# Will this change to a Trainium2 kernel pass its check?

The kernel runs 3 model parts in a row (loftr, wavlm, wan) on the 8 cores of one Trainium2 chip. It is written with Tile and Bass and kept as a source tree under src/, which a build step joins into one file. The check builds it, runs it in the instruction-level simulator with the race detector on, and compares the outputs with a reference. The source before the change passes.

## The change

~~~diff
--- a/src/loftr/front.py
+++ b/src/loftr/front.py
@@ -16,7 +16,7 @@
     s.at["percore"] = s.load(k["percore"][:, :], ins["percore"][bass.ds(me * 128, 128), :], k["percore"])
     for name in ("k", "v", "q"):
         s.tiles(("l", name), t["l_w" + name], ins["loftr_w_" + name])
-        if name == "q":
+        if name == "k":
             s.at["table"] = s.load(k["table"][:, :], ins["table"][:, 128:], k["table"])
     for lane, vectors in ((s.rows, (("g_a", 0), ("b_a", 6))), (s.small, (("g_m", 12), ("b_m", 18)))):
         for name, row in vectors:
--- a/src/schedule.py
+++ b/src/schedule.py
@@ -74,9 +74,6 @@
     wan.spread(h, k, n)
     wan.fold(h, n, range(0, 3))
     wan.keep_warm(h, k, 14)
-    x.after(w["w_xg1"][:, :, :, :])
-    x.gather((n["n_kv2g"][:, :, :, :, :].rearrange("p r t a c -> p r (t a c)"), flat3(n["n_kvs2"][:, :, :, :].rearrange("p t a c -> p t (a c)"))),
-             stream="quiet")
     with s.block(h, "stream_mod", gate=w["w_xg1"]):
         wan_loads.mod_columns(h, s, n, ins, 1)
     wavlm.feed_forward(h, k, w)
@@ -92,10 +89,7 @@
     x.gather((flat(n["n_ng"]), flat3(n["n_wn"])))
     wan.modulation(h, k, n, 1)
     x.gather((n["n_modg1"][:, :].rearrange("p (r c) -> p r c", r=8), n["n_msend1"][:, :]))
-    wan.normal_keys(h, k, n)
-    x.settle("quiet")
-    wan.turn_keys(h, k, n)
-    wan.keep_warm(h, k, 4)
+    wan.keep_warm(h, k, 8)
     with s.block(h, "stream_cq1", gate=n["n_ng"]):
         wan_loads.square(s, n, ins, "cq", range(1, 3))
         wan_loads.square(s, n, ins, "o", range(0, 2))
@@ -107,6 +101,9 @@
         wan_loads.square(s, n, ins, "o", range(2, 4))
     wan.self_attention(h, k, n)
     x.scatter((flat(n["n_recv"]), flat(n["n_send"])))
+    x.gather((n["n_kv2g"][:, :, :, :, :].rearrange("p r t a c -> p r (t a c)"), flat3(n["n_kvs2"][:, :, :, :].rearrange("p t a c -> p t (a c)"))),
+             stream="quiet")
+    x.settle("quiet")
     wan.keep_warm(h, k, 14)
     wan.spread_rest(h, n)
     wan.zeros(h, n)
--- a/src/wan/layer.py
+++ b/src/wan/layer.py
@@ -25,17 +25,6 @@
         h.pe.holds(*_names(t, "mem", "memT"), k["ident"], *h.bank[0:3])
         h.act.holds(t["n_memT"], h.bank[1])
         h.dve.holds(t["n_memT"], h.bank[0], h.bank[2])
-def normal_keys(h, k, t):
-    with h.section("wan_normal_keys"):
-        crosskv.normal_keys(h, k, t)
-        h.act.holds(*_names(t, "kv2g", "junk", "r2"))
-        h.dve.holds(*_names(t, "kv2g", "r2"))
-def turn_keys(h, k, t):
-    with h.section("wan_turn_keys"):
-        crosskv.turn_keys(h, k, t, h.bank[0:3])
-        h.pe.holds(t["n_kv2g"], k["ident"], *h.bank[0:3])
-        h.act.holds(*_names(t, "gg", "k2T"), h.bank[1])
-        h.dve.holds(*_names(t, "gg", "k2T"), k["vecs2"], h.bank[0], h.bank[2])
 def spread(h, k, t):
     with h.section("wan_spread"):
         mod.slot_bias(h, k, t, h.bank[5], mod.spread(h, t, 0))
@@ -94,15 +83,17 @@
 def token_stages(h, k, t, w):
     with h.section("wan_tokens"):
         x2b = tokens.output(h, k, t, w["w_y"][:, :, :])
-        q = tokens.queries(h, k, t, x2b)
-        cmix = tokens.cross(h, k, t, q)
+        crosskv.normal_keys(h, k, t)
+        tokens.queries(h, k, t, x2b)
+        crosskv.turn_keys(h, k, t, [h.bank[i] for i in (3, 4, 2)])
+        cmix = tokens.cross(h, k, t)
         x3b = tokens.cross_output(h, k, t, cmix)
         tokens.second_norm(h, k, t, x3b)
         h.table(GELU)
         h.pe.holds(*_names(t, "mixB", "bias", "x2b", "sq", "q2p", "k2T", "p2", "pT2", "kv2g", "cmix", "wco0", "wco1", "wco2", "wco3", "x3b"))
         h.pe.holds(k["pick64"], k["ones"], k["ident"], *h.bank)
-        h.act.holds(*_names(t, "x2", "x2b", "sq", "rs", "p2", "neg", "tot", "pT2", "cmix", "x3", "x3b", "c", "n", "mods"), *h.bank)
-        h.dve.holds(*_names(t, "mixB", "x2", "mods", "q2p", "rs", "neg", "tot", "p2", "pT2", "cmix", "x3", "c", "n"), w["w_y"], *h.bank)
+        h.act.holds(*_names(t, "x2", "x2b", "sq", "rs", "p2", "neg", "tot", "pT2", "cmix", "x3", "x3b", "c", "n", "mods", "kv2g", "junk", "r2", "gg", "k2T"), *h.bank)
+        h.dve.holds(*_names(t, "mixB", "x2", "mods", "q2p", "rs", "neg", "tot", "p2", "pT2", "cmix", "x3", "c", "n", "kv2g", "gg", "r2", "k2T"), w["w_y"], k["vecs2"], *h.bank)
 def feed_forward(h, k, t):
     with h.section("wan_ffn"):
         bias = k["vecs2"][:, B_UP : B_UP + 5]
--- a/src/wan/tokens.py
+++ b/src/wan/tokens.py
@@ -56,7 +56,6 @@
             kk = 6 * b + i
             ins = nc.tensor.matmul(total, lhsT=k["ones"][:, :], rhs=t["n_sq"][:, kk, :], start=kk == 0, stop=kk == KT - 1)
     act.wait(pe, pe.up(ins))
-    filler(h, k, h.bank[3])(4)
     scale = norms.rsqrt(h, t["n_rs"][:, :], total, 1.0 / D, EPS, factor=math.log(SCALE))
     dve.wait(act, scale)
     rs = t["n_rs"][:, :].unsqueeze(1).unsqueeze(1).to_broadcast([128, 3, 2, N])
@@ -64,10 +63,11 @@
         out = t["n_q2p"][:, 3 * b : 3 * b + 3, 0:4:3, :]
         ins = nc.vector.tensor_tensor(out, bank[:, 0:384].rearrange("p (a e n) -> p a e n", e=2, n=N), rs, ALU.mult)
     return dve.up(ins)
-def cross(h, k, t, q):
+def cross(h, k, t):
     have = []
     nc, pe, act, dve = h.nc, h.pe, h.act, h.dve
-    pe.wait(dve, q)
+    pe.wait(dve, dve.n)
+    pe.wait(act, act.n)
     def score(pair, out):
         for hh in range(2):
             ins = nc.tensor.matmul(
~~~

## Review

The change moves the gather of n_kv2g behind the scatter, folds the key sections into wan_tokens and moves the table load to the first pass of a loop. This reading of src/schedule.py is to show the old place of the moved n_kv2g gather.

~~~text
$ cat -n src/schedule.py | sed -n '1,80p'
1	from src.common import consts
2	from src.common.arena import Arena, BF16
3	from src.common.exchange import ROWS, Exchange
4	from src.common.lanes import Hands, Lane
5	from src.common.root import Rows
6	from src.common.stream import Stream
7	from src.loftr import front as loftr_front
8	from src.loftr import layer as loftr
9	from src.loftr import plan as loftr_plan
10	from src.loftr.config import NA, NB
11	from src.wan import layer as wan
12	from src.wan import loads as wan_loads
13	from src.wan import plan as wan_plan
14	from src.wavlm import layer as wavlm
15	from src.wavlm import plan as wavlm_plan
16	from src.wavlm import qkv as wavlm_loads
17	from src.wavlm.exchange import window
18	def flat(t, pattern="p a b c -> p a (b c)"):
19	    return t[:, :, :, :].rearrange(pattern)
20	def flat3(t):
21	    return t[:, :, :].rearrange("p a b -> p (a b)")
22	def run(tc, ins, outs):
23	    nc = tc.nc
24	    arena = Arena(nc)
25	    h = Hands(tc)
26	    s = Stream(tc)
27	    x = Exchange(tc)
28	    s.small, s.rows, s.late, s.bias = (Lane(tc, None, n) for n in ("small", "rows", "late", "bias"))
29	    k = arena.plan(consts.ROWS)
30	    l, w, n = arena.plan(loftr_plan.ROWS), arena.plan(wavlm_plan.ROWS), arena.plan(wan_plan.ROWS)
31	    ins = {name: v[:] for name, v in ins.items()}
32	    ins["table"] = nc.inline_tensor(consts.table_data(), name="table_in")[:, :]
33	    ins["percore"] = nc.inline_tensor(consts.per_core_data().reshape(8 * 128, consts.PER_CORE), name="percore_in")[:, :]
34	    y0, y1 = Rows(nc, "y0_all", NA + NB, BF16), Rows(nc, "y1_all", NA, BF16)
35	    loftr.opening(h, s, k, l, ins)
36	    with s.block(h, "stream_loftr", small=[s.late]):
37	        wan_loads.mem_rows(s, n, ins)
38	        wan_loads.cross_columns(s, n, ins)
39	        wan_loads.bias_rows(s.late, nc.sync, n, ins)
40	    wavlm.zeros(h, k, w)
41	    x.scatter((l["l_got"][:, :], l["l_send"][:, :]), pattern=ROWS)
42	    with s.block(h, "stream_loftr_o", gate=l["l_got"]):
43	        loftr_front.later_loads(s, l, ins, ("o",))
44	    loftr.queries(h, k, l)
45	    loftr.prefix(h, k, l)
46	    x.scatter((l["l_pab"][:, :], l["l_pre"][:, :]), pattern=ROWS)
47	    loftr.inside(h, k, l)
48	    wan.mem_columns(h, k, n)
49	    with s.block(h, "stream_wavlm", gate=l["l_pab"], small=[s.late, s.bias]):
50	        loftr_front.later_loads(s, l, ins, ("mup", "mdown"))
51	        wavlm_loads.bias_loads(s.bias, nc.sync, w, ins)
52	        wavlm_loads.loads(s, w, ins, ("k", "v", "q"))
53	        wavlm_loads.small_loads(h, s.late, nc.sync, k, w, ins)
54	        wan_loads.vector_rows(h, s.late, nc.sync, k["rows2"], ins)
55	    loftr.closing(h, k, l, n)
56	    loftr.feed_forward(h, k, l)
57	    wavlm.project(h, s, k, w, l["l_y"], l["l_y"][:, :, 0:NA])
58	    window(x, w)
59	    loftr.rows_out(h, k, l)
60	    wan.keep_warm(h, k, 16)
61	    with s.block(h, "stream_raw", gate=w["w_vn"], small=[s.late]):
62	        wavlm_loads.loads(s, w, ins, ("o",))
63	        wan_loads.mod_columns(h, s, n, ins, 0)
64	        wavlm_loads.ffn_loads(s, w, ins)
65	        wan_loads.slot_columns(h, s, n, ins)
66	        wan_loads.late_small(h, s.late, nc.sync, n, ins)
67	    wavlm.attention(h, k, w)
68	    wavlm.vector_table(h, k, w)
69	    wan.cond(h, k, n)
70	    wan.modulation(h, k, n, 0)
71	    x.gather((n["n_modg0"][:, :].rearrange("p (r c) -> p r c", r=8), n["n_msend0"][:, :]))
72	    wavlm.close_attention(h, k, w, l["l_y"], l["l_y"][:, :, 0:NA])
73	    x.gather(*((flat(w[f"w_xg{c}"]), flat3(w[f"w_nb{c}"])) for c in range(2)))
74	    wan.spread(h, k, n)
75	    wan.fold(h, n, range(0, 3))
76	    wan.keep_warm(h, k, 14)
77	    x.after(w["w_xg1"][:, :, :, :])
78	    x.gather((n["n_kv2g"][:, :, :, :, :].rearrange("p r t a c -> p r (t a c)"), flat3(n["n_kvs2"][:, :, :, :].rearrange("p t a c -> p t (a c)"))),
79	             stream="quiet")
80	    with s.block(h, "stream_mod", gate=w["w_xg1"]):
~~~

The lines put the old n_kv2g gather at lines 77 to 79, on stream quiet after w_xg1. This reading of the rest of src/schedule.py is to show what runs between there and the scatter of n_send.

~~~text
$ cat -n src/schedule.py | sed -n '80,150p'
80	    with s.block(h, "stream_mod", gate=w["w_xg1"]):
81	        wan_loads.mod_columns(h, s, n, ins, 1)
82	    wavlm.feed_forward(h, k, w)
83	    x.scatter(*((flat(w[f"w_parts{c}"]), flat(w[f"w_part{c}"])) for c in range(2)))
84	    wan.rope_tables(h, k, n)
85	    wan.fold(h, n, range(3, 6))
86	    wan.keep_warm(h, k, 8)
87	    with s.block(h, "stream_cq3", gate=w["w_parts1"]):
88	        wan_loads.square(s, n, ins, "cq", range(3, 4))
89	        wan_loads.square(s, n, ins, "cq", range(0, 1))
90	    wavlm.finish(h, k, w)
91	    wan.input_norm(h, k, n, w)
92	    x.gather((flat(n["n_ng"]), flat3(n["n_wn"])))
93	    wan.modulation(h, k, n, 1)
94	    x.gather((n["n_modg1"][:, :].rearrange("p (r c) -> p r c", r=8), n["n_msend1"][:, :]))
95	    wan.normal_keys(h, k, n)
96	    x.settle("quiet")
97	    wan.turn_keys(h, k, n)
98	    wan.keep_warm(h, k, 4)
99	    with s.block(h, "stream_cq1", gate=n["n_ng"]):
100	        wan_loads.square(s, n, ins, "cq", range(1, 3))
101	        wan_loads.square(s, n, ins, "o", range(0, 2))
102	    wan.queries_keys(h, k, n)
103	    x.gather((n["n_sg"][:, :], n["n_srow"][:, :]), pattern="R p f -> S (R p) f")
104	    wan.values_rope(h, k, n)
105	    wan.keep_warm(h, k, 6, bank=5)
106	    with s.block(h, "stream_co", gate=n["n_sg"]):
107	        wan_loads.square(s, n, ins, "o", range(2, 4))
108	    wan.self_attention(h, k, n)
109	    x.scatter((flat(n["n_recv"]), flat(n["n_send"])))
110	    wan.keep_warm(h, k, 14)
111	    wan.spread_rest(h, n)
112	    wan.zeros(h, n)
113	    wavlm.rows_out(h, k, w)
114	    with s.block(h, "stream_last", gate=n["n_recv"]):
115	        wan_loads.square(s, n, ins, "co", range(0, 4))
116	    wan.token_stages(h, k, n, w)
117	    with s.block(h, "stream_ffn", small=[s.bias]):
118	        wan_loads.feed_forward(s, n, ins)
119	        for rows in (y0, y1):
120	            rows.clear(s.bias, nc.sync, n["n_zero"])
121	    x.gather(*((flat(n[f"n_hg{c}"]), flat3(n[f"n_h3{c}"])) for c in range(4)))
122	    x.after(n["n_hg3"][:, :, :, :])
123	    y0.send(x, l["l_ynat"])
124	    y1.send(x, w["w_ynat"])
125	    gate = nc.sync.keepalive_nop([nc.sync.lower_ap(n["n_hg3"][:, :, :, :])])
126	    with tc.issue_after(gate.ins):
127	        y0.store(nc.sync, outs[0][0 : 8 * NA, :], 0, NA)
128	        y0.store(nc.sync, outs[0][8 * NA :, :], NA, NB)
129	        y1.store(nc.sync, outs[1][:, :])
130	    wan.keep_warm(h, k, 12)
131	    x.settle_all()
132	    wan.feed_forward(h, k, n)
133	    x.scatter(*((flat(n[f"n_parts{c}"]), flat(n[f"n_part{c}"])) for c in range(4)))
134	    wan.finish(h, k, n)
135	    yall = [n[f"n_yall{b}"] for b in range(2)]
136	    x.direct([y[:, :, :] for y in yall], lambda rank: [(y[:, rank, :], n[f"n_ynat{b}"][:, :]) for b, y in enumerate(yall)],
137	             lambda rank: [0], "root")
138	    x.settle_all()
139	    for b, y in enumerate(yall):
140	        dst = outs[2][:, b * 768 : b * 768 + 768].rearrange("(r p) f -> p r f", p=NA)
141	        (nc.sync, nc.scalar)[b].dma_start(out=dst, in_=y[:, :, :])
~~~

Lines 80 to 109 put sections and the scatter of n_send between both places. Hazards to work out: overlapping bytes of later-living tiles, the settle count, the wait on q that cross now replaces by one on dve.n. How does src/common/exchange.py count and settle a stream?

~~~text
$ cat -n src/common/exchange.py | sed -n '1,60p'
1	from contextlib import ExitStack
2	from src.common.direct import send_all
3	ALL = [list(range(8))]
4	RING = 8
5	STREAMS = 3
6	GATHER, SCATTER, ROWS = "R p f -> S p R f", "R p S f -> S p R f", "R (S p) f -> S (R p) f"
7	class Exchange:
8	    def __init__(self, tc):
9	        self.tc, self.last, self.open, self.taken, self.turn = tc, None, {}, 0, 0
10	    def settle_all(self):
11	        for stream in list(self.open):
12	            self.settle(stream)
13	    def settle(self, stream):
14	        if stream in self.open:
15	            cc, slot, count, sources, _ = self.open.pop(stream)
16	            cc.wait_inc(slot, count, acquire_for_writing=sources, block_collective=True)
17	    def _take(self, slots, stream):
18	        self.settle(stream)
19	        self.taken += slots
20	        for other in [o for o, sends in self.open.items() if self.taken - sends[-1] > RING]:
21	            self.settle(other)
22	    def _sends(self, pairs, stream=None, **how):
23	        tc = self.tc
24	        if stream is None:
25	            stream = self.turn % STREAMS
26	            self.turn += 1
27	        with ExitStack() as stack:
28	            if self.last is not None:
29	                stack.enter_context(tc.issue_after(self.last))
30	            self._take(len(pairs) + 1, stream)
31	            outs = [dst for dst, _ in pairs]
32	            cc = stack.enter_context(tc.collective(replica_groups=ALL, shared_outs=outs, sems=len(pairs) + 1, stream=stream))
33	            *slots, sent = cc.sems
34	            incs = [
35	                cc.remote_dma_broadcast_einops(dst, src, remote_sem=got, local_sem=sent, **how)
36	                for got, (dst, src) in zip(slots, pairs)
37	            ]
38	            for got, inc, (dst, _) in zip(slots, incs, pairs):
39	                cc.wait_inc(got, inc, acquire=[dst])
40	            own = tc.nc.gpsimd.remote_dma_broadcast_local_sem_inc * len(pairs)
41	            self.open[stream] = (cc, sent, own, [src for _, src in pairs], self.taken - len(pairs) - 1)
42	            self.last = cc.last_trigger.ins
43	    def gather(self, *pairs, pattern=GATHER, stream=None):
44	        self._sends(pairs, stream=stream, repeat=pattern)
45	    def scatter(self, *pairs, pattern=SCATTER):
46	        self._sends(pairs, rearrange=pattern)
47	    def after(self, arrived):
48	        pool = self.tc.nc.gpsimd
49	        with self.tc.issue_after(self.last):
50	            gate = pool.keepalive_nop([pool.lower_ap(arrived)])
51	        self.last = gate.ins
52	    def direct(self, outs, parcels, targets, stream):
53	        tc = self.tc
54	        with ExitStack() as stack:
55	            if self.last is not None:
56	                stack.enter_context(tc.issue_after(self.last))
57	            self._take(len(outs) + 1, stream)
58	            cc = stack.enter_context(tc.collective(
59	                replica_groups=ALL, shared_outs=outs, sems=len(outs) + 1, stream=stream, alternate_barrier_sems=True))
60	            send_all(tc, cc, parcels, targets, outs)
~~~

src/common/exchange.py lines 13 to 20 and 38 to 42 answer it: settle waits on the sent slot of an open stream, and each arrival has its own slot. Which byte ranges does src/wan/plan.py give n_kv2g, n_kvs2, n_k2T, n_gg, n_r2 and n_junk?

~~~text
$ cat -n src/wan/plan.py | sed -n '1,78p'
1	from src.common.arena import BF16, F32
2	ROWS = [
3	    ("n_wmod0", [128, 12, 384], BF16, "W1", 36864),
4	    ("n_wmod1", [128, 12, 768], BF16, "W1", 46080),
5	    *((f"n_wo{q}", [128, 3, 1536], BF16, "W1", 9216 * q) for q in range(4)),
6	    *((f"n_wcq{q}", [128, 3, 1536], BF16, "W1", 36864 + 9216 * q) for q in range(4)),
7	    *((f"n_wco{q}", [128, 3, 1536], BF16, "W2", 9216 * q) for q in range(4)),
8	    ("n_wup", [128, 12, 560], BF16, "W1", 0),
9	    ("n_wdown", [112, 5, 1536], BF16, "W1", 13440),
10	    *((f"n_hg{c}", [128, 8, 3, 64], BF16, "W1", 36864 + 3072 * c) for c in range(4)),
11	    *((f"n_part{c}", [128, 8, 3, 64], BF16, "W1", 49152 + 3072 * c) for c in range(4)),
12	    *((f"n_parts{c}", [128, 8, 3, 64], BF16, "W1", 61440 + 3072 * c) for c in range(4)),
13	    ("n_raw", [128, 12, 3, 256], BF16, "W1", 0),
14	    ("n_wckv", [128, 12, 384], BF16, "WM", 18432),
15	    ("n_wf", [128, 6, 6, 128], BF16, "WF", 0),
16	    ("n_mem", [128, 2, 1536], BF16, "W2", 36864),
17	    ("n_memT", [128, 12, 256], BF16, "W2", 27648),
18	    ("n_junk", [128, 1536], BF16, "AC", 33472),
19	    ("n_junk32", [128, 2, 3, 128], F32, "W2", 30720),
20	    ("n_kvs2", [128, 2, 2, 192], BF16, "WM", 12288),
21	    ("n_kv2g", [128, 8, 2, 2, 192], BF16, "WM", 0),
22	    ("n_k2T", [128, 12, 256], BF16, "WM", 12288),
23	    ("n_modg0", [128, 24], F32, "CK", 15456),
24	    ("n_modg1", [128, 48], F32, "CK", 15552),
25	    ("n_mods", [128, 72], F32, "CK", 15744),
26	    ("n_sc", [128, 12], BF16, "CK", 16032),
27	    ("n_mod0", [128, 12], BF16, "CK", 16064),
28	    ("n_bslot", [128, 8], F32, "CK", 16096),
29	    ("n_btmp", [128, 6], F32, "CK", 16320),
30	    ("n_msend0", [128, 3], F32, "CK", 16160),
31	    ("n_msend1", [128, 6], F32, "CK", 16192),
32	    ("n_gg", [128, 12], F32, "CK", 16224),
33	    ("n_r2", [128, 2], F32, "CK", 16288),
34	    ("n_bias", [12, 4, 128], BF16, "CK", 7264),
35	    ("n_bckv", [1, 384], BF16, "CK", 5152),
36	    ("n_wn", [128, 6, 64], BF16, "AC", 29888),
37	    ("n_ng", [128, 8, 6, 64], BF16, "W2", 18432),
38	    ("n_csn", [128, 12, 64], BF16, "W1", 64512),
39	    ("n_dup", [128, 12, 128], BF16, "W2", 24576),
40	    ("n_cs", [128, 2, 768], BF16, "WM", 24576),
41	    ("n_kq", [128, 1792], BF16, "AC", 0),
42	    ("n_rot", [128, 1792], BF16, "AC", 3584),
43	    ("n_sqr", [128, 2, 512], BF16, "AC", 7168),
44	    ("n_t1", [128, 2, 512], BF16, "AC", 9216),
45	    ("n_t2", [128, 2, 512], BF16, "AC", 33472),
46	    ("n_rk", [128, 512], F32, "AC", 11264),
47	    ("n_p", [128, 3, 512], BF16, "AC", 13312),
48	    ("n_v", [128, 4, 256], BF16, "AC", 16384),
49	    ("n_pT", [128, 4, 768], BF16, "WM", 18432),
50	    ("n_srow", [1, 1024], BF16, "AC", 25280),
51	    ("n_sg", [8, 1024], BF16, "AC", 31424),
52	    ("n_neg", [128, 6], F32, "AC", 23296),
53	    ("n_tot", [128, 6], F32, "AC", 23328),
54	    ("n_rq", [128, 6], F32, "AC", 23360),
55	    ("n_send", [128, 8, 2, 64], BF16, "AC", 18432),
56	    ("n_recv", [128, 8, 2, 64], BF16, "AC", 20480),
57	    ("n_mixB", [128, 4, 64], BF16, "AC", 22784),
58	    ("n_x2", [128, 12, 64], F32, "W2", 36864),
59	    ("n_x2b", [128, 12, 64], BF16, "W2", 39936),
60	    ("n_x3", [128, 12, 64], F32, "W2", 41472),
61	    ("n_x3b", [128, 12, 64], BF16, "W2", 44544),
62	    ("n_q2p", [128, 6, 4, 64], BF16, "AC", 0),
63	    ("n_p2", [128, 6, 256], BF16, "AC", 3072),
64	    ("n_pT2", [128, 12, 128], BF16, "AC", 6144),
65	    ("n_cmix", [128, 12, 64], BF16, "AC", 9216),
66	    ("n_c", [128, 12, 64], F32, "AC", 10752),
67	    ("n_sq", [128, 12, 64], BF16, "AC", 13824),
68	    ("n_n", [128, 12, 64], BF16, "AC", 15360),
69	    *((f"n_h3{c}", [128, 3, 64], BF16, "AC", 16896 + 384 * c) for c in range(4)),
70	    ("n_rs", [128, 64], F32, "AC", 22528),
71	    ("n_hid", [112, 5, 512], BF16, "WM", 18432),
72	    ("n_y", [128, 12, 64], BF16, "AC", 0),
73	    ("n_zero", [128, 768], BF16, "AC", 33472),
74	    ("n_ynat0", [64, 768], BF16, "AC", 3072),
75	    ("n_ynat1", [64, 768], BF16, "AC", 4608),
76	    ("n_yall0", [64, 8, 768], BF16, "WM", 0),
77	    ("n_yall1", [64, 8, 768], BF16, "AC", 6144),
78	]
~~~

src/wan/plan.py lines 18 and 73 put n_junk and n_zero both at AC 33472, and lines 20 and 22 put n_kvs2 and n_k2T both at WM 12288. Who writes and reads n_zero, n_junk and junk32 across src/, and in which files?

~~~text
$ grep -rnE 'n_zero|n_junk|"zero"|"junk|33472|w_ynat|l_ynat' src
src/wan/layer.py:31:        h.act.holds(*_names(t, "kv2g", "junk", "r2"))
src/wan/layer.py:51:        h.act.holds(*_names(t, "raw", "mods", "junk32"))
src/wan/layer.py:52:        h.dve.holds(*_names(t, "raw", "mods", "wf", "junk32"))
src/wan/layer.py:90:    with h.section("wan_zeros"):
src/wan/layer.py:91:        h.nc.gpsimd.memset(t["n_zero"][:, :], 0.0)
src/wan/layer.py:93:        h.pool.holds(t["n_q2p"], t["n_zero"])
src/wan/crosskv.py:45:        junk = t["n_junk"][:, :].rearrange("p (r c) -> p r c", r=8)
src/wan/plan.py:18:    ("n_junk", [128, 1536], BF16, "AC", 33472),
src/wan/plan.py:19:    ("n_junk32", [128, 2, 3, 128], F32, "W2", 30720),
src/wan/plan.py:45:    ("n_t2", [128, 2, 512], BF16, "AC", 33472),
src/wan/plan.py:73:    ("n_zero", [128, 768], BF16, "AC", 33472),
src/wan/mod.py:66:            tmp = t["n_junk32"][:, slot, :, :]
src/wavlm/layer.py:59:        h.act.holds(t["w_ynat"], h.bank[3])
src/wavlm/close.py:44:    act.up(nc.scalar.copy(t["w_ynat"][:, :], view))
src/wavlm/plan.py:36:    ("w_ynat", [64, 768], BF16, "AC", 28352),
src/schedule.py:120:            rows.clear(s.bias, nc.sync, n["n_zero"])
src/schedule.py:123:    y0.send(x, l["l_ynat"])
src/schedule.py:124:    y1.send(x, w["w_ynat"])
src/loftr/layer.py:87:        h.act.holds(t["l_ynat"], h.bank[1])
src/loftr/close.py:48:    return act.up(nc.scalar.copy(t["l_ynat"][:, :], view))
src/loftr/plan.py:37:    ("l_ynat", [80, 768], BF16, "AC", 23744),
~~~

src/wan/layer.py line 91 clears n_zero and src/schedule.py line 120 reads it, while src/wan/crosskv.py line 45 takes n_junk at the same offset. What does normal_keys write to n_junk, on which engine, and which counts do normal_keys and turn_keys wait for?

~~~text
$ cat -n src/wan/crosskv.py | sed -n '1,74p'
1	import math
2	from concourse import mybir
3	from src.common import norms
4	from src.wan.config import D, EPS, G_CK, G_CQ
5	ALU, ACT = mybir.AluOpType, mybir.ActivationFunctionType
6	BF16 = mybir.dt.bfloat16
7	def turn_mem(h, k, t, banks):
8	    nc, pe, act, dve = h.nc, h.pe, h.act, h.dve
9	    for b, bank in enumerate(banks):
10	        view = bank[:, :].bitcast(BF16)
11	        for i in range(4):
12	            for tt in range(2):
13	                at = i * 256 + tt * 128
14	                src = t["n_mem"][:, tt, (b * 4 + i) * 128 : (b * 4 + i) * 128 + 128]
15	                ins = nc.tensor.transpose(view[:, at : at + 128], src, k["ident"][:, :])
16	        turned = pe.up(ins)
17	        lane, copy = (act, nc.scalar.copy) if b % 2 else (dve, nc.vector.tensor_copy)
18	        lane.wait(pe, turned)
19	        have = lane.up(copy(t["n_memT"][:, b * 4 : b * 4 + 4, :], view.rearrange("p (k r) -> p k r", r=256)))
20	        pe.wait(lane, have)
21	def project(h, k, t, banks):
22	    nc, pe = h.nc, h.pe
23	    counts = []
24	    for tt, bank in enumerate(banks):
25	        out = bank[:, 0:384]
26	        nc.tensor.matmul(out, lhsT=k["ones"][0:1, :], rhs=t["n_bckv"][0:1, :], start=True, stop=False)
27	        for kk in range(12):
28	            ins = nc.tensor.matmul(out, lhsT=t["n_memT"][:, kk, tt * 128 : tt * 128 + 128], rhs=t["n_wckv"][:, kk, :], start=False, stop=kk == 11)
29	        counts.append(pe.up(ins))
30	    return counts
31	def store(h, t, banks, counts):
32	    nc, act, dve = h.nc, h.act, h.dve
33	    for tt, bank in enumerate(banks):
34	        lane, copy = (act, nc.scalar.copy) if tt else (dve, nc.vector.tensor_copy)
35	        lane.wait(h.pe, counts[tt])
36	        lane.holds(t["n_kvs2"], at=lane.up(copy(t["n_kvs2"][:, tt, :, :], bank[:, 0:384].rearrange("p (a c) -> p a c", a=2))))
37	def pieces(head):
38	    core, at = divmod(head * 128, 192)
39	    return [(core, at, 128, 0)] if at <= 64 else [(core, at, 64, 0), (core + 1, 0, 64, 64)]
40	def _rows(t, tt):
41	    return t["n_kv2g"][:, :, tt, 0, :]
42	def normal_keys(h, k, t):
43	    nc, act, dve = h.nc, h.act, h.dve
44	    for tt in range(2):
45	        junk = t["n_junk"][:, :].rearrange("p (r c) -> p r c", r=8)
46	        act.then(nc.scalar.activation(junk, _rows(t, tt), ACT.Square, accum_out=t["n_r2"][:, tt : tt + 1]))
47	    dve.wait(act, norms.rsqrt(h, t["n_r2"][:, :], t["n_r2"][:, :], 1.0 / D, EPS))
48	    for tt in range(2):
49	        ins = nc.vector.tensor_scalar(_rows(t, tt), _rows(t, tt), t["n_r2"][:, tt : tt + 1], None, ALU.mult)
50	    dve.up(ins)
51	def turn_keys(h, k, t, banks):
52	    nc, pe, act, dve = h.nc, h.pe, h.act, h.dve
53	    vecs = k["vecs2"]
54	    act.wait(dve, dve.up(nc.vector.tensor_tensor(t["n_gg"][:, :], vecs[:, G_CQ : G_CQ + 12], vecs[:, G_CK : G_CK + 12], ALU.mult)))
55	    dve.wait(dve, dve.n)
56	    for b, bank in enumerate(banks):
57	        view = bank[:, :].bitcast(BF16)
58	        for i in range(4):
59	            head = b * 4 + i
60	            for tt in range(2):
61	                for core, c, width, row in pieces(head):
62	                    out = view[row : row + width, i * 256 + tt * 128 : i * 256 + tt * 128 + 128]
63	                    ins = nc.tensor.transpose(out, _rows(t, tt)[:, core, c : c + width], k["ident"][:, :])
64	        turned = pe.up(ins)
65	        lane = act if b % 2 else dve
66	        lane.wait(pe, turned)
67	        for i in range(4):
68	            head = b * 4 + i
69	            out, src, g = t["n_k2T"][:, head, :], view[:, i * 256 : i * 256 + 256], t["n_gg"][:, head : head + 1]
70	            if lane is act:
71	                ins = nc.scalar.activation(out, src, ACT.Copy, scale=g)
72	            else:
73	                ins = nc.vector.tensor_scalar(out, src, g, None, ALU.mult)
74	        lane.up(ins)
~~~

Lines 44 to 46 of src/wan/crosskv.py answer the first part: the activation writes 1536 columns of n_junk, on the bytes of n_zero; waits stand at lines 46, 47, 54, 55 and 66. What do wan_zeros and wan_tokens declare in src/wan/layer.py, and which section follows?

~~~text
$ cat -n src/wan/layer.py | sed -n '80,126p'
80	        h.act.holds(t["n_v"], *h.bank[6:8])
81	        h.dve.holds(*_names(t, "v", "kq", "cs", "t1", "t2", "rot"), *h.bank[0:4], *h.bank[6:8])
82	def self_attention(h, k, t):
83	    with h.section("wan_selfatt"):
84	        keys, rq = selfatt.scales(h, k, t)
85	        selfatt.attention(h, k, t, keys, rq)
86	        h.pe.holds(*_names(t, "sg", "rot", "p", "v", "pT"), k["ones"], k["ident"], *h.bank)
87	        h.act.holds(*_names(t, "rk", "rq", "p", "neg", "tot", "pT", "send", "bslot"), *h.bank)
88	        h.dve.holds(*_names(t, "rk", "rq", "rot", "p", "neg", "tot", "pT", "send", "bslot"), k["percore"], *h.bank)
89	def zeros(h, t):
90	    with h.section("wan_zeros"):
91	        h.nc.gpsimd.memset(t["n_zero"][:, :], 0.0)
92	        h.pool.up(h.nc.gpsimd.memset(t["n_q2p"][:, :, 1:3, :], 0.0))
93	        h.pool.holds(t["n_q2p"], t["n_zero"])
94	def token_stages(h, k, t, w):
95	    with h.section("wan_tokens"):
96	        x2b = tokens.output(h, k, t, w["w_y"][:, :, :])
97	        q = tokens.queries(h, k, t, x2b)
98	        cmix = tokens.cross(h, k, t, q)
99	        x3b = tokens.cross_output(h, k, t, cmix)
100	        tokens.second_norm(h, k, t, x3b)
101	        h.table(GELU)
102	        h.pe.holds(*_names(t, "mixB", "bias", "x2b", "sq", "q2p", "k2T", "p2", "pT2", "kv2g", "cmix", "wco0", "wco1", "wco2", "wco3", "x3b"))
103	        h.pe.holds(k["pick64"], k["ones"], k["ident"], *h.bank)
104	        h.act.holds(*_names(t, "x2", "x2b", "sq", "rs", "p2", "neg", "tot", "pT2", "cmix", "x3", "x3b", "c", "n", "mods"), *h.bank)
105	        h.dve.holds(*_names(t, "mixB", "x2", "mods", "q2p", "rs", "neg", "tot", "p2", "pT2", "cmix", "x3", "c", "n"), w["w_y"], *h.bank)
106	def feed_forward(h, k, t):
107	    with h.section("wan_ffn"):
108	        bias = k["vecs2"][:, B_UP : B_UP + 5]
109	        x = _names(t, *(f"hg{c}" for c in range(4)))
110	        have = ffn.up(h, x=x, w=t["n_wup"], bias=bias, hid=t["n_hid"], tiles=UP_TILES, rows=UP_ROWS, banks=h.bank)
111	        h.pool.wait(h.act, have[0])
112	        for b in range(2):
113	            ins = h.nc.gpsimd.memset(t[f"n_yall{b}"][:, :, :], 0.0)
114	        h.pool.up(ins)
115	        h.pool.holds(*_names(t, "yall0", "yall1"))
116	        part = _names(t, *(f"part{c}" for c in range(4)))
117	        ffn.down(h, hid=t["n_hid"], w=t["n_wdown"], part=part, tiles=UP_TILES, rows=UP_ROWS, banks=h.bank, have=have, reuse=UP_TILES)
118	        h.pe.holds(*x, *_names(t, "wup", "wdown", "hid"), *h.bank)
119	        h.act.holds(t["n_hid"], k["vecs2"], *h.bank)
120	        h.dve.holds(*h.bank)
121	def finish(h, k, t):
122	    with h.section("wan_finish"):
123	        close.finish(h, k, t)
124	        h.pe.holds(*_names(t, "parts0", "parts1", "parts2", "parts3", "bias", "y"), k["pick64"], k["ident"], *h.bank[0:4])
125	        h.act.holds(*_names(t, "x2", "y"), *h.bank[0:4])
126	        h.dve.holds(*_names(t, "x2", "x3", "mods"), *h.bank[0:4])
~~~

Lines 90 to 93 of src/wan/layer.py clear n_zero on gpsimd, lines 94 to 105 follow in wan_tokens, and the ffn section comes next; none of these lines writes n_zero again. How does src/common/root.py use n_zero in clear?

~~~text
$ cat -n src/common/root.py | sed -n '1,14p'
1	class Rows:
2	    def __init__(self, nc, name, rows, dtype):
3	        self.nc, self.rows = nc, rows
4	        self.all = nc.dram_tensor(name, [8, rows, 768], dtype)
5	    def clear(self, lane, engine, zero):
6	        dst = self.all[:, :, :].rearrange("r p f -> (r p f)").rearrange("(a b f) -> a b f", a=128, f=768)
7	        src = zero[:, :].unsqueeze(1).to_broadcast([128, self.rows * 8 // 128, 768])
8	        lane.up(engine.dma_start(out=dst, in_=src), 16)
9	        lane.holds(self.all, zero)
10	    def send(self, x, src):
11	        x.direct([self.all[:, :, :]], lambda rank: [(self.all[rank, :, :], src[:, :])], lambda rank: [0], "root")
12	    def store(self, engine, out, first=0, rows=None):
13	        rows = rows or self.rows
14	        engine.dma_start(out=out.rearrange("(r p) f -> r p f", p=rows), in_=self.all[:, first : first + rows, :])
~~~

Lines 5 to 9 of src/common/root.py answer it: clear copies n_zero by DMA over the whole y0_all and y1_all. The layer lines list tiles per lane with holds in each section. In src/common/lanes.py, to which count does a section hold its tiles, and how do wait, then and up count?

~~~text
$ cat -n src/common/lanes.py | sed -n '1,49p'
1	from contextlib import contextmanager
2	LN_EXP, GELU = "natural_log_exp_and_others", "gelu_apprx_tanh_and_others"
3	class Lane:
4	    def __init__(self, tc, engine, name):
5	        self.e, self.sem, self.n, self.held = engine, tc.alloc_semaphore(name), 0, []
6	    def up(self, ins, by=1):
7	        ins.then_inc(self.sem, by)
8	        self.n += by
9	        return self.n
10	    def then(self, ins):
11	        self.wait(self, self.up(ins))
12	        return self.n
13	    def wait(self, lane, count):
14	        if count:
15	            self.e.wait_ge(lane.sem, count)
16	    def holds(self, *tensors, at=None):
17	        self.held.append((at, [t[:] for t in tensors]))
18	class Hands:
19	    def __init__(self, tc):
20	        self.tc, self.nc = tc, tc.nc
21	        nc = tc.nc
22	        self.pe, self.act, self.dve, self.pool = (
23	            Lane(tc, e, n) for e, n in ((nc.tensor, "pe"), (nc.scalar, "act"), (nc.vector, "dve"), (nc.gpsimd, "pool"))
24	        )
25	        self.sp = Lane(tc, nc.sync, "sp")
26	        self.lanes = [self.pe, self.act, self.dve, self.pool, self.sp]
27	        self._me = {}
28	        self.bank = [nc.alloc_psum_tensor(f"bank{i}", [128, 512]) for i in range(8)]
29	    def me(self, engine):
30	        key = str(engine.engine)
31	        if key not in self._me:
32	            self._me[key] = engine.partition_id()
33	        return self._me[key]
34	    def table(self, name):
35	        self.nc.scalar.preload_act_table_set(name)
36	    @contextmanager
37	    def section(self, name, extra=()):
38	        done = {}
39	        lanes = [*self.lanes, *extra]
40	        for lane in lanes:
41	            lane.n, lane.held = 0, []
42	        with self.tc.tile_critical(name=name, done=done):
43	            yield
44	            for lane in lanes:
45	                assert lane.n or not lane.held, f"{name}: {lane.sem} holds tensors but never counts"
46	                if lane.n:
47	                    done[(lane.sem, lane.n)] = []
48	                for at, tensors in lane.held:
49	                    done.setdefault((lane.sem, at or lane.n), []).extend(tensors)
~~~

In src/common/lanes.py a section holds tiles to the count given as at, or else to the last count of the lane, while waits between the lanes inside a section are explicit. The plan lines put n_junk over n_zero. In src/wan/tokens.py, what do the output and queries stages wait for, and which banks do they use beside turn_keys banks 3, 4 and 2?

~~~text
$ cat -n src/wan/tokens.py | sed -n '1,80p'
1	import math
2	from concourse import mybir
3	from src.common import attend, matmul, norms
4	from src.common.warm import filler
5	from src.wan.crosskv import pieces
6	from src.wan.config import D, EPS, GATE1, KT, N, SCALE, SCALE2, SHIFT2
7	ALU, ACT = mybir.AluOpType, mybir.ActivationFunctionType
8	def tiles(bank, n=N):
9	    return bank[:, 0 : 6 * n].rearrange("p (k n) -> p k n", n=n)
10	def quarters(t, name):
11	    return lambda k: t[f"n_w{name}{k // 3}"][:, k % 3, :]
12	def gated(h, t, *, banks, done, gate, base, out, at=0):
13	    nc, dve = h.nc, h.dve
14	    counts = []
15	    for b, bank in enumerate(banks):
16	        cols = slice(at + 6 * b, at + 6 * b + 6)
17	        dve.wait(h.pe, done[b])
18	        dve.then(nc.vector.tensor_tensor(
19	            t[out][:, cols, :], tiles(bank), t["n_mods"][:, gate + 6 * b : gate + 6 * b + 6].unsqueeze(2).to_broadcast([128, 6, N]), ALU.mult))
20	        counts.append(dve.up(nc.vector.tensor_tensor(t[out][:, cols, :], t[out][:, cols, :], base(b), ALU.add)))
21	    return counts
22	def halves(wait, counts):
23	    return [lambda c=c: wait(c) for c in counts]
24	def output(h, k, t, y):
25	    nc, pe, act, dve = h.nc, h.pe, h.act, h.dve
26	    recv = t["n_recv"]
27	    pairs = recv[:, :, :, :].rearrange("p (j e) a n -> p j e a n", e=2)
28	    mixB = dve.up(nc.vector.tensor_tensor(t["n_mixB"][:, :, :], pairs[:, :, 0, 1, :], pairs[:, :, 1, 1, :], ALU.add))
29	    def mix(head):
30	        j, i = divmod(head, 3)
31	        return t["n_mixB"][:, j, :] if i == 1 else recv[:, 2 * j + i // 2, 0, :]
32	    done = matmul.square(
33	        h, banks=h.bank[2:4], w=quarters(t, "o"), x=mix, bias=t["n_bias"][:, 0, :], pick=k["pick64"],
34	        ready=[lambda: pe.wait(dve, mixB), lambda: None])
35	    pe.holds(*(t[f"n_wo{q}"] for q in range(4)), t["n_recv"], at=done[1])
36	    filler(h, k, h.bank[5])(3)
37	    x2 = gated(h, t, banks=h.bank[2:4], done=done, gate=GATE1, base=lambda b: y, out="n_x2")
38	    counts = []
39	    for b in range(2):
40	        act.wait(dve, x2[b])
41	        counts.append(act.up(nc.scalar.copy(t["n_x2b"][:, 6 * b : 6 * b + 6, :], t["n_x2"][:, 6 * b : 6 * b + 6, :])))
42	    return counts
43	def queries(h, k, t, x2b):
44	    nc, pe, act, dve = h.nc, h.pe, h.act, h.dve
45	    banks = h.bank[5:7]
46	    done = matmul.square(
47	        h, banks=banks, w=quarters(t, "cq"), x=t["n_x2b"], bias=t["n_bias"][:, 1, :], pick=k["pick64"],
48	        ready=halves(lambda c: pe.wait(act, c), x2b))
49	    pe.holds(*(t[f"n_wcq{q}"] for q in range(4)), at=done[1])
50	    total = h.bank[7][:, 0:N]
51	    for b, bank in enumerate(banks):
52	        act.wait(pe, done[b])
53	        sq = act.up(nc.scalar.activation(t["n_sq"][:, 6 * b : 6 * b + 6, :], tiles(bank), ACT.Square))
54	        pe.wait(act, sq)
55	        for i in range(6):
56	            kk = 6 * b + i
57	            ins = nc.tensor.matmul(total, lhsT=k["ones"][:, :], rhs=t["n_sq"][:, kk, :], start=kk == 0, stop=kk == KT - 1)
58	    act.wait(pe, pe.up(ins))
59	    filler(h, k, h.bank[3])(4)
60	    scale = norms.rsqrt(h, t["n_rs"][:, :], total, 1.0 / D, EPS, factor=math.log(SCALE))
61	    dve.wait(act, scale)
62	    rs = t["n_rs"][:, :].unsqueeze(1).unsqueeze(1).to_broadcast([128, 3, 2, N])
63	    for b, bank in enumerate(banks):
64	        out = t["n_q2p"][:, 3 * b : 3 * b + 3, 0:4:3, :]
65	        ins = nc.vector.tensor_tensor(out, bank[:, 0:384].rearrange("p (a e n) -> p a e n", e=2, n=N), rs, ALU.mult)
66	    return dve.up(ins)
67	def cross(h, k, t, q):
68	    have = []
69	    nc, pe, act, dve = h.nc, h.pe, h.act, h.dve
70	    pe.wait(dve, q)
71	    def score(pair, out):
72	        for hh in range(2):
73	            ins = nc.tensor.matmul(
74	                out, lhsT=t["n_q2p"][:, pair, 2 * hh : 2 * hh + 2, :], rhs=t["n_k2T"][:, 2 * pair + hh, :],
75	                start=hh == 0, stop=hh == 1, skip_group_check=True,
76	            )
77	        return ins
78	    done = attend.weights(
79	        h, k, score=score, banks=h.bank[0:3], p=t["n_p2"], pT=t["n_pT2"], neg=t["n_neg"], total=t["n_tot"], turn_banks=h.bank[3:5],
80	        fill=filler(h, k, h.bank[7]),
~~~

In src/wan/tokens.py lines 43 to 66, PE waits for x2b and sq counts of ACT, and turn_keys itself puts no wait on PE before its transposes of n_kv2g. Does rsqrt in src/common/norms.py put a wait between the DVE scaling and later ACT or PE work?

~~~text
$ cat -n src/common/norms.py | sed -n '1,47p'
1	from concourse import mybir
2	ALU = mybir.AluOpType
3	ACT = mybir.ActivationFunctionType
4	def over_tiles(ap, kt):
5	    return ap.unsqueeze(1).to_broadcast([ap.shape[0], kt, ap.shape[-1]])
6	def center_and_scale(h, *, x, xb, ready, ones, banks, c, sq, rs, out, kt, n, eps, fill=lambda n: None, gaps=(3, 5)):
7	    nc, pe, act, dve = h.nc, h.pe, h.act, h.dve
8	    d = float(kt * 128)
9	    b0, b1 = (b[:, 0:n] for b in banks)
10	    for k in range(kt):
11	        ready(k)
12	        ins = nc.tensor.matmul(b0, lhsT=ones, rhs=xb[:, k, :], start=k == 0, stop=k == kt - 1)
13	    summed = pe.up(ins)
14	    fill(gaps[0])
15	    dve.wait(pe, summed)
16	    centred = dve.up(nc.vector.scalar_tensor_tensor(c, over_tiles(b0, kt), -1.0 / d, x, ALU.mult, ALU.add))
17	    act.wait(dve, centred)
18	    squared = act.up(nc.scalar.activation(sq, c, ACT.Square))
19	    pe.wait(act, squared)
20	    for k in range(kt):
21	        ins = nc.tensor.matmul(b1, lhsT=ones, rhs=sq[:, k, :], start=k == 0, stop=k == kt - 1)
22	    act.wait(pe, pe.up(ins))
23	    fill(gaps[1])
24	    scale = rsqrt(h, rs, b1, 1.0 / d, eps)
25	    dve.wait(act, scale)
26	    return dve.up(nc.vector.tensor_tensor(out, c, over_tiles(rs, kt), ALU.mult))
27	def rsqrt(h, out, x, scale, eps, factor=0.0):
28	    h.act.then(h.nc.scalar.activation(out, x, ACT.Ln, bias=eps, scale=scale))
29	    return h.act.up(h.nc.scalar.activation(out, out, ACT.Exp, bias=factor, scale=-0.5))
30	def gain_and_bias(h, *, x, out, gain, bias, kt, chunks=()):
31	    nc, act, dve = h.nc, h.act, h.dve
32	    have = dve.n
33	    act.wait(dve, have)
34	    dve.wait(dve, have)
35	    for k in range(kt):
36	        dst = chunks[k // 3][:, k % 3, :] if chunks else out[:, k, :]
37	        g, b = gain[:, k : k + 1], bias[:, k : k + 1]
38	        if k % 3 == 2:
39	            act.up(nc.scalar.activation(dst, x[:, k, :], ACT.Identity, bias=b, scale=g))
40	        else:
41	            ins = nc.vector.tensor_scalar(dst, x[:, k, :], g, b, ALU.mult, ALU.add)
42	        if k % 3 == 1:
43	            dve.up(ins)
44	        if chunks and k % 3 == 2:
45	            dve.holds(chunks[k // 3], at=dve.n)
46	            act.holds(chunks[k // 3], at=act.n)
47	    return [(dve, dve.n), (act, act.n)]
~~~

src/common/norms.py lines 28 and 29 use ACT alone. The queries stage in src/wan/tokens.py calls matmul.square before the transposes. In src/common/matmul.py, which waits does PE meet inside square, and could one of them reach the DVE scaling of n_kv2g?

~~~text
$ cat -n src/common/matmul.py | sed -n '1,48p'
1	from concourse import mybir
2	BF16 = mybir.dt.bfloat16
3	def bias_cols(nc, out, bias, pick, tiles, n, first=0):
4	    rows = bias.shape[0]
5	    return nc.tensor.matmul(
6	        out, lhsT=bias, rhs=pick[0:rows, first : first + tiles, 0:n], start=True, stop=False, skip_group_check=True
7	    )
8	def weight_cols(nc, bank, w, x, ks, tiles, n, first=0, wait=None, last=True):
9	    ins = None
10	    for t in range(tiles):
11	        for k in ks:
12	            if wait is not None:
13	                wait(t, k)
14	            ins = nc.tensor.matmul(
15	                bank[:, t * n : (t + 1) * n],
16	                lhsT=(w(k) if callable(w) else w[:, k, :])[:, (first + t) * 128 : (first + t + 1) * 128],
17	                rhs=x(k) if callable(x) else x[:, k, :],
18	                start=False,
19	                stop=last and k == ks[-1],
20	                skip_group_check=True,
21	            )
22	    return ins
23	def transposes(nc, outs, ins, identity):
24	    last = None
25	    for o, i in zip(outs, ins):
26	        last = nc.tensor.transpose(o, i, identity)
27	    return last
28	def token_rows(nc, banks, x, w, bias, ones, kt, n, width, wait=None):
29	    for i, bank in enumerate(banks):
30	        cols = slice(i * width, (i + 1) * width)
31	        out = bank[0:n, 0:width]
32	        nc.tensor.matmul(out, lhsT=ones[0:1, 0:n], rhs=bias[0:1, cols], start=True, stop=False)
33	        for k in range(kt):
34	            if wait is not None:
35	                wait(i, k)
36	            ins = nc.tensor.matmul(out, lhsT=x[:, k, 0:n], rhs=w[:, k, cols], start=False, stop=k == kt - 1)
37	    return ins
38	def square(h, *, banks, w, x, bias, pick, ready, n=64):
39	    counts = []
40	    for b, bank in enumerate(banks):
41	        bias_cols(h.nc, bank[:, 0 : 6 * n], bias, pick, 6, n, first=6 * b)
42	    for half in range(2):
43	        ready[half]()
44	        for b, bank in enumerate(banks):
45	            ins = weight_cols(h.nc, bank, w, x, range(6 * half, 6 * half + 6), 6, n, first=6 * b, last=half == 1)
46	            if half:
47	                counts.append(h.pe.up(ins))
48	    return counts
~~~

src/common/matmul.py square calls only the given ready waits: no PE wait on the DVE scaling was seen. Does the changed kernel stop at the PE transposes of n_kv2g?

## Verdict

1. The change puts normal_keys, queries, turn_keys and cross into one section and moves the n_kv2g gather behind the n_send scatter.
2. n_kvs2 and n_k2T share WM 12288; settle still waits for the sent slot (src/common/exchange.py lines 13 to 16).
3. Banks 3, 4, 2: PE waits for x2b through halves, which follows the DVE reads of banks 2 and 3.
4. n_junk covers n_zero at AC 33472. wan_zeros clears n_zero before wan_tokens, ACT then writes squares there, and clear copies them to y0_all and y1_all: likely wrong values, but later.
5. Heaviest: DVE scales the n_kv2g keys (src/wan/crosskv.py line 49) and PE transposes them (line 63). Two sections separated them before.
6. Now PE has the waits on ACT in queries (x2b, sq); ACT ran rsqrt before sq but does not wait for the scaling.
7. square adds nothing, and the new pe.wait in cross comes after the transposes. Waits between the lanes inside a section are explicit.
8. So the write and the read of n_kv2g are unordered, and the detector likely reports a data race.

Forecast: data race.

## The check

~~~text
tile_stack_loftr_wavlm_wan.py: 40 modules, 2067 lines
E   concourse.bass_interp.WorkerRaceCondition: Worker process crashed during simulation: 2 (exit code 1), 3 (exit code 1), 4 (exit code 1), 5 (exit code 1), 6 (exit code 1), 7 (exit code 1), 8 (exit code 1)
E   Worker 2 raised bass_rust.RaceCondition: Single-core race (core 1)
E   READ(timed_kernel/n_kv2g_219) without proper synchronization with prior op WRITE(timed_kernel/n_kv2g_219) which is DVE instruction #164, but this READ is only synchronized with DVE instructions through #163.
E   Prior Instruction I-4212 : DVE TensorScalarPtr wait:S[DMAHOSTGEN2_88]>=48 out=[dt.bfloat16@timed_kernel/n_kv2g_219_set:[[6144, 128], [768, 8], [1, 192]]] in=[dt.bfloat16@timed_kernel/n_kv2g_219_set:[[6144, 128], [768, 8], [1, 192]], dt.float32@timed_kernel/n_r2_231_set:[[2, 128], [1, 1]]] op0=AluOpType.mult reverse0=False op1=AluOpType.bypass reverse1=False apply_transpose=False is_tensor_scalar_addr=False is_scalar_tensor_tensor=False is_tensor_tensor_scan=False negate_second_output=False  layer=timed_kernel
E   Current Instruction I-4390 :  PE Matmult wait:S[DMAHOSTGEN2_88]>=48 out=[dt.bfloat16@bank3_set:[[1024, 128], [1, 128]]] in=[dt.bfloat16@timed_kernel/ident_94_set:[[128, 128], [1, 128]], dt.bfloat16@timed_kernel/n_kv2g_219_set:[[6144, 128], [1, 128]]] start_tensor_calc=True stop_tensor_calc=True is_transpose=True tile_size=(128, 128) tile_position=(0, 0)  layer=timed_kernel
E   Prior WRITE AP: PhysicalAccessPattern(ap=[[6144, 128], [768, 8], [1, 192]], offset=0, dtype=dt.bfloat16, dynamic_ap_info=None, memref='timed_kernel/n_kv2g_219', memsetref='timed_kernel/n_kv2g_219_set', shape_register=None, bass_ap=None)
E   Current READ AP: PhysicalAccessPattern(ap=[[6144, 128], [1, 128]], offset=0, dtype=dt.bfloat16, dynamic_ap_info=None, memref='timed_kernel/n_kv2g_219', memsetref='timed_kernel/n_kv2g_219_set', shape_register=None, bass_ap=None)
E   Shadow view of prior WRITE:1916
E   Shadow view of current READ:487
E   Prior Instruction Traceback:
E     File "test_sim_stack_loftr_wavlm_wan.py", line 1161, in test_tile_stack_loftr_wavlm_wan
E       _rtest()
E     File "test_sim_stack_loftr_wavlm_wan.py", line 867, in test_tile_stack_loftr_wavlm_wan
E       _ret = tile_stack_loftr_wavlm_wan_kernel(tc, ins, outs)
E     File "src/main.py:17, in tile_stack_loftr_wavlm_wan_kernel
E       schedule__run(tc, ins, outs)
E     File "src/schedule.py:113, in schedule__run
E       wan_layer__token_stages(h, k, n, w)
E     File "src/wan/layer.py:86, in wan_layer__token_stages
E       wan_crosskv__normal_keys(h, k, t)
E     File "src/wan/crosskv.py:49, in wan_crosskv__normal_keys
E       ins = nc.vector.tensor_scalar(wan_crosskv___rows(t, tt), wan_crosskv___rows(t, tt), t["n_r2"][:, tt : tt + 1], None, wan_crosskv__ALU.mult)
E   Current Instruction Traceback:
E     File "test_sim_stack_loftr_wavlm_wan.py", line 1161, in test_tile_stack_loftr_wavlm_wan
E       _rtest()
E     File "test_sim_stack_loftr_wavlm_wan.py", line 867, in test_tile_stack_loftr_wavlm_wan
E       _ret = tile_stack_loftr_wavlm_wan_kernel(tc, ins, outs)
E     File "src/main.py:17, in tile_stack_loftr_wavlm_wan_kernel
E       schedule__run(tc, ins, outs)
E     File "src/schedule.py:113, in schedule__run
E       wan_layer__token_stages(h, k, n, w)
E     File "src/wan/layer.py:88, in wan_layer__token_stages
E       wan_crosskv__turn_keys(h, k, t, [h.bank[i] for i in (3, 4, 2)])
E     File "src/wan/crosskv.py:63, in wan_crosskv__turn_keys
E       ins = nc.tensor.transpose(out, wan_crosskv___rows(t, tt)[:, core, c : c + width], k["ident"][:, :])
E   caused by RuntimeError: in instruction I-4390: OpDebugInfo(OpDebugInfoData { op_name: None, tensorizer_id: None, filename: Some("tile_stack_loftr_wavlm_wan.py"), lineno: Some(733), bass_funcname: Some("wan_crosskv__turn_keys"), kernel_name: Some("test_tile_stack_loftr_wavlm_wan:timed_kernel"), 
E   (The other workers' errors are in this exception's `raised`, and on stderr.)
1 failed
~~~

## Finding the cause

The output names the race: the DVE scaling at src/wan/crosskv.py line 49 against the PE transpose at line 63. A second danger is n_junk over n_zero. Do the users of n_pT, n_hid and n_wckv at WM 18432 leave these bytes free during wan_tokens for n_junk?

~~~text
$ grep -rnE 'n_pT"|n_hid"|n_wckv"|n_cs"|normal_keys|turn_keys|queries\(|"WM"' src
src/wan/tokens.py:43:def queries(h, k, t, x2b):
src/wan/layer.py:46:        h.act.holds(t["n_cs"], h.bank[5])
src/wan/layer.py:86:        crosskv.normal_keys(h, k, t)
src/wan/layer.py:87:        tokens.queries(h, k, t, x2b)
src/wan/layer.py:88:        crosskv.turn_keys(h, k, t, [h.bank[i] for i in (3, 4, 2)])
src/wan/layer.py:101:        have = ffn.up(h, x=x, w=t["n_wup"], bias=bias, hid=t["n_hid"], tiles=UP_TILES, rows=UP_ROWS, banks=h.bank)
src/wan/layer.py:108:        ffn.down(h, hid=t["n_hid"], w=t["n_wdown"], part=part, tiles=UP_TILES, rows=UP_ROWS, banks=h.bank, have=have, reuse=UP_TILES)
src/wan/layer.py:110:        h.act.holds(t["n_hid"], k["vecs2"], *h.bank)
src/wan/crosskv.py:28:            ins = nc.tensor.matmul(out, lhsT=t["n_memT"][:, kk, tt * 128 : tt * 128 + 128], rhs=t["n_wckv"][:, kk, :], start=False, stop=kk == 11)
src/wan/crosskv.py:42:def normal_keys(h, k, t):
src/wan/crosskv.py:51:def turn_keys(h, k, t, banks):
src/wan/rope.py:16:        lane.up(copy(t["n_cs"][:, b, :], view))
src/wan/rope.py:21:    cos, sin = (t["n_cs"][:, i, table : table + n] for i in (0, 1))
src/wan/plan.py:14:    ("n_wckv", [128, 12, 384], BF16, "WM", 18432),
src/wan/plan.py:20:    ("n_kvs2", [128, 2, 2, 192], BF16, "WM", 12288),
src/wan/plan.py:21:    ("n_kv2g", [128, 8, 2, 2, 192], BF16, "WM", 0),
src/wan/plan.py:22:    ("n_k2T", [128, 12, 256], BF16, "WM", 12288),
src/wan/plan.py:40:    ("n_cs", [128, 2, 768], BF16, "WM", 24576),
src/wan/plan.py:49:    ("n_pT", [128, 4, 768], BF16, "WM", 18432),
src/wan/plan.py:71:    ("n_hid", [112, 5, 512], BF16, "WM", 18432),
src/wan/plan.py:76:    ("n_yall0", [64, 8, 768], BF16, "WM", 0),
src/wan/loads.py:33:            s.load(t["n_wckv"][:, rows, i * 192 : i * 192 + 192], src[:, rows, :], t["n_wckv"])
src/wan/selfatt.py:63:        moved[u] = act.up(nc.scalar.copy(t["n_pT"][:, :, u * 128 : u * 128 + 128], view.rearrange("p (r t) -> p r t", r=4)))
src/wan/selfatt.py:89:        ins = nc.tensor.matmul(h.bank[0][:, :], lhsT=t["n_v"][:, rt, 0:128], rhs=t["n_pT"][:, rt, 0:512], start=rt == 0, stop=rt == 3)
src/wan/selfatt.py:99:        ins = nc.tensor.matmul(h.bank[1][:, 0:256], lhsT=t["n_v"][:, rt, 128:256], rhs=t["n_pT"][:, rt, 512:768], start=rt == 0, stop=rt == 3)
src/schedule.py:44:    loftr.queries(h, k, l)
src/loftr/layer.py:42:def queries(h, k, t):
src/loftr/layer.py:44:        front.queries(h, k, t)
src/loftr/layer.py:70:        h.pe.holds(*_names(t, "mix", "mixT", "x1b", "sq", "wo", "bias"), n["n_memT"], n["n_wckv"], n["n_bckv"], *h.bank[1:6])
src/loftr/front.py:84:def queries(h, k, t):
src/loftr/plan.py:22:    ("l_qa", [128, 12, 128], BF16, "WM", 0),
src/loftr/plan.py:23:    ("l_qb", [128, 12, 128], BF16, "WM", 3072),
src/loftr/plan.py:30:    ("l_sm", [80, 12, 128], BF16, "WM", 6144),
~~~

The lines put n_pT in src/wan/selfatt.py, n_hid in the later ffn section and n_wckv in the early projection, so WM 18432 to 21504 (18432 plus 1536 columns of 2 bytes) carries none of them in wan_tokens. Does the check pass with a PE wait for the scaled keys and with n_junk there?

The message names a PE read of n_kv2g, src/wan/crosskv.py line 63, after the DVE scaling at line 49, DVE instruction 164, while PE knows DVE only through 163. The change put normal_keys and turn_keys into section wan_tokens, src/wan/layer.py lines 86 and 88, where waits between the lanes are explicit. PE meets ACT counts in queries; ACT runs rsqrt before sq but does not wait for the scaling. The former section edge supplied that wait. The same move sets off a second fault further on: n_junk and n_zero share AC 33472, and the squares now follow the clearing in wan_zeros, so the row clearing in stream_ffn would read squares. The patch makes PE wait for the scaling count and moves n_junk to WM 18432.

~~~diff
--- a/src/wan/crosskv.py
+++ b/src/wan/crosskv.py
@@ -47,7 +47,7 @@
     dve.wait(act, norms.rsqrt(h, t["n_r2"][:, :], t["n_r2"][:, :], 1.0 / D, EPS))
     for tt in range(2):
         ins = nc.vector.tensor_scalar(_rows(t, tt), _rows(t, tt), t["n_r2"][:, tt : tt + 1], None, ALU.mult)
-    dve.up(ins)
+    return dve.up(ins)
 def turn_keys(h, k, t, banks):
     nc, pe, act, dve = h.nc, h.pe, h.act, h.dve
     vecs = k["vecs2"]
--- a/src/wan/layer.py
+++ b/src/wan/layer.py
@@ -83,8 +83,9 @@
 def token_stages(h, k, t, w):
     with h.section("wan_tokens"):
         x2b = tokens.output(h, k, t, w["w_y"][:, :, :])
-        crosskv.normal_keys(h, k, t)
+        keys = crosskv.normal_keys(h, k, t)
         tokens.queries(h, k, t, x2b)
+        h.pe.wait(h.dve, keys)
         crosskv.turn_keys(h, k, t, [h.bank[i] for i in (3, 4, 2)])
         cmix = tokens.cross(h, k, t)
         x3b = tokens.cross_output(h, k, t, cmix)
--- a/src/wan/plan.py
+++ b/src/wan/plan.py
@@ -15,7 +15,7 @@
     ("n_wf", [128, 6, 6, 128], BF16, "WF", 0),
     ("n_mem", [128, 2, 1536], BF16, "W2", 36864),
     ("n_memT", [128, 12, 256], BF16, "W2", 27648),
-    ("n_junk", [128, 1536], BF16, "AC", 33472),
+    ("n_junk", [128, 1536], BF16, "WM", 18432),
     ("n_junk32", [128, 2, 3, 128], F32, "W2", 30720),
     ("n_kvs2", [128, 2, 2, 192], BF16, "WM", 12288),
     ("n_kv2g", [128, 8, 2, 2, 192], BF16, "WM", 0),
~~~

The race on n_kv2g should go, because PE now waits for the DVE count of the scaling, and the clearing DMAs should read n_zero as cleared. The kernel likely passes; the remaining risk is Pool queue order around the moved gather, which was not traced to the end.

~~~text
tile_stack_loftr_wavlm_wan.py: 40 modules, 2068 lines
Relative error of output 0 in the simulator: 3.018e-03
Relative error of output 1 in the simulator: 8.434e-03
Relative error of output 2 in the simulator: 8.074e-03
1 passed
~~~

The fix was run again with one part left out at a time (lines of the changed kernel):
- src/wan/crosskv.py:50: needed; without it: E   concourse.bass_interp.WorkerRaceCondition: Worker process crashed during simulation: 1 (exit code 1), 2 (exit code 1), 4 (exit code 1), 5 (exit code 1), 7 (exit code 1)
- src/wan/layer.py:86: needed; without it: E   NameError: name 'keys' is not defined
- src/wan/layer.py:88: needed; without it: E   concourse.bass_interp.WorkerRaceCondition: Worker process crashed during simulation: 1 (exit code 1), 2 (exit code 1), 3 (exit code 1), 5 (exit code 1), 6 (exit code 1), 7 (exit code 1), 8 (exit c
- src/wan/plan.py:18: needed; without it: E   concourse.bass_interp.WorkerFailure: Worker process crashed during simulation: 1 (exit code 1), 2 (exit code 1), 3 (exit code 1), 4 (exit code 1), 5 (exit code 1), 6 (exit code 1), 7 (exit code 1)

## Why

The change puts normal_keys and turn_keys into one section, wan_tokens. There DVE scales n_kv2g (src/wan/crosskv.py line 49) and PE transposes it (line 63); between them PE waits in queries for ACT counts, which ACT reaches without waiting for the scaling. The check reported RaceCondition on n_kv2g: the write is DVE instruction 164, and PE was synchronized through 163. With the PE wait at src/wan/layer.py line 88 left out, WorkerRaceCondition returned; that line names no tile. The change also lets n_junk overwrite n_zero at AC 33472 after wan_zeros; with n_junk left there the run ended in WorkerFailure, whose printed line names no access. Scaling and transposing n_kv2g held in two sections that list it, and in one section with a PE wait for the scaling's count; one without that wait raced.

Read before the verdict: src/schedule.py:1-80, src/schedule.py:80-150, src/common/exchange.py:1-60, src/wan/plan.py:1-78, src/wan/crosskv.py:1-74, src/wan/layer.py:80-126, src/common/root.py:1-14, src/common/lanes.py:1-49, src/wan/tokens.py:1-80, src/common/norms.py:1-47, src/common/matmul.py:1-48.
